# Will this change to a Trainium2 kernel pass its check?

The kernel runs 3 model parts in a row (beit, qwen317, starcoder3) on the 8 cores of one Trainium2 chip. It is written with Tile and Bass and kept as a source tree under src/, which a build step joins into one file. The check builds it, runs it in the instruction-level simulator with the race detector on, and compares the outputs with a reference. The source before the change passes.

## The change

~~~diff
--- a/src/sections/second.py
+++ b/src/sections/second.py
@@ -18,10 +18,10 @@
     mlp.turn_pe(k, Q, 1)
     mlp.down_pe(k, Q, 0, lambda: mlp.turn_pe(k, Q, 2))
     q_mlp.up_pe(k, 3)
-    q_mlp.up_pe(k, 4)
+    q_mlp.up_pe(k, 4, lambda: s_norm.sum_pe(k, 0))
     mlp.turn_pe(k, Q, 3)
-    s_norm.sum_pe(k, 0)
-    q_mlp.up_pe(k, 5, lambda: s_norm.total_pe(k, 0))
+    s_norm.total_pe(k, 0)
+    q_mlp.up_pe(k, 5)
     mlp.turn_pe(k, Q, 4)
     mlp.down_pe(k, Q, 1, lambda: mlp.turn_pe(k, Q, 5))
     s_mlp.up_pe(k, 0)
@@ -40,8 +40,8 @@
         q_mlp.up_act(k, u)
     mlp.down_act(k, Q, 0)
     q_mlp.up_act(k, 3)
+    s_norm.out_act(k, 0)
     q_mlp.up_act(k, 4)
-    s_norm.out_act(k, 0)
     s_norm.root_act(k, 0)
     k.warm("Silu", 6)
     q_mlp.up_act(k, 5)
@@ -69,9 +69,9 @@
     mlp.down_dve(k, Q, 0)
     mlp.order_dve(k, Q, 1)
     q_mlp.up_dve(k, 3)
+    s_norm.out_dve(k, 0)
     q_mlp.up_dve(k, 4)
     mlp.turn_dve(k, Q, 3)
-    s_norm.out_dve(k, 0)
     s_norm.moments_dve(k, 0)
     s_norm.norm_dve(k, 0)
     q_mlp.up_dve(k, 5)
~~~

## Review

The change moves the sum and total steps of s_norm on the PE queue and the out steps on the Act and DVE queues. This read asks what second.py issues per engine around those lines, before the change.

~~~text
$ cat -n src/sections/second.py | sed -n '1,80p'
1	from src.beit import tail as b_tail
2	from src.common import exchange, mlp, stream
3	from src.qwen import mlp as q_mlp
4	from src.qwen import oproj as q_oproj
5	from src.star import load as s_load
6	from src.star import mlp as s_mlp
7	from src.star import norm as s_norm
8	Q, S = q_mlp.M, s_mlp.M
9	FIRST_USED = ("q_hx0", "q_hx1", "m_tok", "s_hx0", "s_hx1", "s_bup", "q_recv", "q_y1T", "q_y1", "m_hid", "m_silu", "s_mom", "s_t", "s_h", "s_h_all", "s_wup", "s_wdown", "s_bd", "s_res", "s_part", "s_recv", "s_xa", "s_xb", "s_xr")
10	USED = (*FIRST_USED, "b_y0", "ident", "pick", "ones", "ones32", "twos32", "eps5", "eps6", "warm", "vecs2", "b_y0T", "q_recv_o", "q_h2T", "q_h2_all", "q_wgu", "q_wdown", "q_part", "q_x1T",
11	        "r_sq", "r_g", "r_tok", "r_rs")
12	def pe(k):
13	    q_mlp.up_pe(k, 0, lambda: q_oproj.sum_pe(k, 1))
14	    q_oproj.square_pe(k, 1)
15	    q_mlp.up_pe(k, 1)
16	    mlp.turn_pe(k, Q, 0)
17	    q_mlp.up_pe(k, 2)
18	    mlp.turn_pe(k, Q, 1)
19	    mlp.down_pe(k, Q, 0, lambda: mlp.turn_pe(k, Q, 2))
20	    q_mlp.up_pe(k, 3)
21	    q_mlp.up_pe(k, 4)
22	    mlp.turn_pe(k, Q, 3)
23	    s_norm.sum_pe(k, 0)
24	    q_mlp.up_pe(k, 5, lambda: s_norm.total_pe(k, 0))
25	    mlp.turn_pe(k, Q, 4)
26	    mlp.down_pe(k, Q, 1, lambda: mlp.turn_pe(k, Q, 5))
27	    s_mlp.up_pe(k, 0)
28	    s_mlp.up_pe(k, 1)
29	    s_norm.rows_pe(k, 0)
30	    mlp.turn_pe(k, S, 0)
31	    s_mlp.up_pe(k, 2, lambda: s_norm.sum_pe(k, 1))
32	    mlp.turn_pe(k, S, 1)
33	    s_norm.total_pe(k, 1)
34	    mlp.down_pe(k, S, 0, lambda: mlp.turn_pe(k, S, 2))
35	    s_norm.rows_pe(k, 1)
36	def act(k):
37	    q_oproj.rows_act(k, 1)
38	    k.warm("Silu", 3)
39	    for u in (0, 1, 2):
40	        q_mlp.up_act(k, u)
41	    mlp.down_act(k, Q, 0)
42	    q_mlp.up_act(k, 3)
43	    q_mlp.up_act(k, 4)
44	    s_norm.out_act(k, 0)
45	    s_norm.root_act(k, 0)
46	    k.warm("Silu", 6)
47	    q_mlp.up_act(k, 5)
48	    mlp.down_act(k, Q, 1)
49	    s_norm.rows_act(k, 0)
50	    k.warm("Gelu_apprx_tanh", 4)
51	    for u in (0, 1):
52	        s_mlp.up_act(k, u)
53	    s_norm.out_act(k, 1)
54	    s_mlp.up_act(k, 2)
55	    s_norm.root_act(k, 1)
56	    k.warm("Gelu_apprx_tanh", 5)
57	    mlp.down_act(k, S, 0)
58	    s_norm.rows_act(k, 1)
59	def dve(k):
60	    mlp.order_dve(k, Q, 0)
61	    q_oproj.rows_dve(k, 1)
62	    q_oproj.norm_dve(k, 1)
63	    q_mlp.up_dve(k, 0)
64	    q_mlp.up_dve(k, 1)
65	    mlp.turn_dve(k, Q, 0)
66	    q_mlp.up_dve(k, 2)
67	    mlp.turn_dve(k, Q, 1)
68	    mlp.turn_dve(k, Q, 2)
69	    mlp.down_dve(k, Q, 0)
70	    mlp.order_dve(k, Q, 1)
71	    q_mlp.up_dve(k, 3)
72	    q_mlp.up_dve(k, 4)
73	    mlp.turn_dve(k, Q, 3)
74	    s_norm.out_dve(k, 0)
75	    s_norm.moments_dve(k, 0)
76	    s_norm.norm_dve(k, 0)
77	    q_mlp.up_dve(k, 5)
78	    mlp.turn_dve(k, Q, 4)
79	    mlp.turn_dve(k, Q, 5)
80	    mlp.down_dve(k, Q, 1)
~~~

Lines 20 to 24, 42 to 45 and 71 to 76 hold the old orders on three queues; line 80 is not the end of second.py. This read asks how the file goes on and which other queues it fills.

~~~text
$ cat -n src/sections/second.py | sed -n '80,159p'
80	    mlp.down_dve(k, Q, 1)
81	    mlp.order_dve(k, S, 0)
82	    s_norm.order_dve(k, 0)
83	    mlp.turn_dve(k, S, 0)
84	    s_norm.out_dve(k, 1)
85	    mlp.turn_dve(k, S, 1)
86	    s_norm.moments_dve(k, 1)
87	    mlp.turn_dve(k, S, 2)
88	    s_norm.norm_dve(k, 1)
89	    mlp.down_dve(k, S, 0)
90	    s_norm.order_dve(k, 1)
91	    mlp.order_dve(k, S, 1)
92	def pool(k):
93	    q_oproj.norm_pool(k, 1)
94	    b_tail.rows_pool(k)
95	    mlp.down_pool(k, Q, 0)
96	    s_norm.norm_pool(k, 0)
97	    mlp.down_pool(k, Q, 1)
98	    s_norm.rows_pool(k, 0)
99	    s_mlp.bias_pool(k, 0)
100	    s_norm.norm_pool(k, 1)
101	    mlp.down_pool(k, S, 0)
102	    s_norm.rows_pool(k, 1)
103	    s_mlp.bias_pool(k, 1)
104	def sp(k):
105	    sp = k.nc.sync
106	    stream.issue(k, s_load.loads(k), s_load.WUP, s_load.WUP)
107	    for name, count in (("m_ed", 7), ("m_ea", 7), ("f_p", 6)):
108	        sp.wait_ge(k.sem[name], count)
109	    sp.nop().then_inc(k.sem["end2"], 1)
110	    exchange.first_waits(k, sp, {"y0_in": 5, "y1_in": 2})
111	    sp.nop().then_inc(k.sem["end2"], 1)
~~~

The orders on the three queues are known from second.py lines 12 to 91. This read asks what sum_pe, total_pe, out_act, out_dve, moments_dve and root_act read, write and wait on in the norm file of star.

~~~text
$ cat -n src/star/norm.py | sed -n '1,80p'
1	from src.common import exchange, rows
2	from src.common.consts import column
3	from src.common.counts import ROOT_STAR, STAT_STAR
4	from src.common.kit import ACT, ADD, FREE, MAX, MUL, SUB
5	from src.star.config import D, FT, WRAP
6	SEMS = ("f_p", "f_d", "f_sq", "f_x", "f_rows")
7	REMOTE = ("h3_in0", "h3_in1", "y1_in")
8	ROWS, RES = 256, 384
9	def sum_pe(k, a):
10	    nc, s = k.nc.tensor, k.sem
11	    nc.wait_ge(s[f"p_in{a}"], exchange.LANDED)
12	    nc.wait_ge(*((s["f_rows"], 2) if a else (s["root"], ROOT_STAR)))
13	    rows.add_up(k, k.bank(3), k.sb("q_recv")[:, a, :], WRAP).then_inc(s["f_p"], 1)
14	def out_dve(k, a):
15	    nc, s, y1 = k.nc.vector, k.sem, k.sb("q_y1T")[:, a, 0:256]
16	    nc.wait_ge(s["f_p"], 3 * a + 1)
17	    nc.tensor_tensor(y1, k.bank(3)[:, 0:256], k.sb("q_x1T")[:, a, :], ADD).then_inc(s["f_d"], 1)
18	    nc.wait_ge(s["f_d"], 9 * a + 1)
19	    tok = k.sb("r_tok")[:, a, :].rearrange("p (h s q) -> p s h q", h=2, q=16)
20	    halves = y1.rearrange("p (h n q) -> p h q n", h=2, q=16)
21	    nc.tensor_reduce(tok[:, 0, :, :], halves, axis=FREE, op=ADD)
22	    nc.wait_ge(s["f_sq"], a + 1)
23	    nc.tensor_reduce(tok[:, 1, :, :], k.sb("r_sq")[:, a, :].rearrange("p (h n q) -> p h q n", h=2, q=16), axis=FREE, op=ADD).then_inc(s["stat"], 1)
24	def out_act(k, a):
25	    nc, s = k.nc.scalar, k.sem
26	    nc.wait_ge(s["f_d"], 9 * a + 1)
27	    nc.activation(k.sb("r_sq")[:, a, :], k.sb("q_y1T")[:, a, 0:256], ACT.Square).then_inc(s["f_sq"], 1)
28	def order_dve(k, a):
29	    nc, s, y1 = k.nc.vector, k.sem, k.sb("q_y1T")[:, a, :]
30	    nc.tensor_copy(y1[:, 256:384], y1[:, 0:128]).then_inc(s["f_x"], 1)
31	    if a:
32	        nc.wait_ge(s["f_rows"], 2)
33	    nc.tensor_copy(k.sb("s_xa")[:].rearrange("p (t j q) -> p t j q", t=2, q=16), y1[:, 0:256].rearrange("p (j t q) -> p t j q", t=2, q=16))
34	    nc.wait_ge(s["f_x"], 2 * a + 1)
35	    nc.tensor_copy(k.sb("s_xb")[:].rearrange("p (t j q) -> p t j q", t=3, q=16), y1.rearrange("p (j t q) -> p t j q", t=3, q=16)).then_inc(s["f_x"], 1)
36	def rows_pe(k, a):
37	    nc, s, ps = k.nc.tensor, k.sem, k.bank_bf(3)
38	    nc.wait_ge(s["f_x"], 2 * a + 2)
39	    for n in range(5):
40	        src = k.sb("s_xa")[:, n * 128 : (n + 1) * 128] if n < 2 else k.sb("s_xb")[:, (n - 2) * 128 : (n - 1) * 128]
41	        t = nc.transpose(ps[:, n * 128 : (n + 1) * 128], src, k.sb("ident")[:])
42	    t.then_inc(s["f_p"], 1)
43	def total_pe(k, a):
44	    nc, s, tok = k.nc.tensor, k.sem, k.sb("r_tok")[:, a, :]
45	    nc.wait_ge(s["stat"], STAT_STAR + a + 1)
46	    nc.matmul(k.bank(3)[:, 256:288], k.sb("twos32")[:].to_broadcast([128, 128]), tok[:, 0:32], start=True, stop=False)
47	    nc.matmul(k.bank(3)[:, 256:288], k.sb("ones32")[:].to_broadcast([128, 128]), tok[:, 32:64], start=False, stop=True).then_inc(s["f_p"], 1)
48	def rows_act(k, a):
49	    nc, s = k.nc.scalar, k.sem
50	    nc.wait_ge(s["f_p"], 3 * a + 3)
51	    nc.activation(k.sb("q_y1")[:, a, :], k.bank_bf(3)[:, 0:ROWS], ACT.Copy).then_inc(s["f_rows"], 1)
52	    nc.activation(k.sb("s_xr")[:, a, :], k.bank_bf(3)[:, ROWS : ROWS + RES], ACT.Copy).then_inc(s["f_rows"], 1)
53	def rows_pool(k, a):
54	    k.nc.gpsimd.wait_ge(k.sem["f_rows"], 2 * a + 1)
55	    def place(rank):
56	        return k.y1_all[a * 128 + 16 * rank : a * 128 + 16 * rank + 16, :].rearrange("q (j c) -> j q c", j=8)
57	    exchange.to_first(k, [(place, k.sb("q_y1")[:, a, :])], "y1_in")
58	def moments_dve(k, a):
59	    nc, s, ps = k.nc.vector, k.sem, k.bank(3)
60	    mean, sq, var = (k.sb("s_mom")[:, a, n * 16 : (n + 1) * 16] for n in range(3))
61	    nc.wait_ge(s["f_p"], 3 * a + 2)
62	    nc.tensor_scalar(mean, ps[:, 256:272], 1.0 / D, 0.0, MUL, ADD).then_inc(s["f_d"], 1)
63	    nc.wait_ge(s["f_d"], 9 * a + 2)
64	    nc.tensor_tensor(sq, mean, mean, MUL).then_inc(s["f_d"], 1)
65	    nc.wait_ge(s["f_d"], 9 * a + 3)
66	    nc.scalar_tensor_tensor(var, ps[:, 272:288], 1.0 / D, sq, MUL, SUB).then_inc(s["f_d"], 1)
67	    nc.wait_ge(s["f_d"], 9 * a + 4)
68	    nc.tensor_scalar(var, var, 0.0, 0.0, MAX, ADD).then_inc(s["f_d"], 1)
69	def root_act(k, a):
70	    nc, s = k.nc.scalar, k.sem
71	    nc.wait_ge(s["f_d"], 9 * a + 5)
72	    nc.activation(k.sb("r_rs")[:, a, :], k.sb("s_mom")[:, a, 32:48], ACT.Sqrt, bias=k.sb("eps5")[:]).then_inc(s["root"], 1)
73	def norm_dve(k, a):
74	    nc, s, rs, y1 = k.nc.vector, k.sem, k.sb("r_rs")[:, a, :], k.sb("q_y1T")[:, a, 0:256]
75	    t, g, h = k.sb("s_t")[:, a, :], k.sb("r_g")[:, a, :], k.sb("s_h")[:, a, :]
76	    nc.tensor_tensor(rows.tiles(t), rows.tiles(y1), rows.each_tile(k.sb("s_mom")[:, a, 0:16], WRAP), SUB).then_inc(s["f_d"], 1)
77	    nc.wait_ge(s["root"], ROOT_STAR + a + 1)
78	    nc.reciprocal(rs, rs).then_inc(s["flip"], 1)
79	    nc.wait_ge(s["flip"], ROOT_STAR + a + 1)
80	    nc.wait_ge(s["f_d"], 9 * a + 6)
~~~

The change hands s_norm.sum_pe to q_mlp.up_pe as a callback at unit 4. This read asks at which point up_pe runs its callback, and which PSUM banks up_pe, up_act and up_dve use.

~~~text
$ cat -n src/qwen/mlp.py | sed -n '1,80p'
1	from src.common import stream
2	from src.common.kit import ACT, MUL
3	from src.common.mlp import CHUNK, CHUNKS, ordered
4	from src.qwen import load
5	from src.qwen.config import FT
6	class M:
7	    arrived, gathered, input, tiles, order = "h2_in", "q_h2_all", "q_hx", FT, 0
8	    down, down_load, part, recv = "q_wdown", load.WDOWN, "q_part", "q_recv"
9	    unit, half, first, chunks, sent = 0, 0, 0, 4, 32
10	def up_pe(k, u, halfway=None):
11	    nc, s, a, c = k.nc.tensor, k.sem, u // CHUNKS, u % CHUNKS
12	    if a == 0:
13	        stream.landed(k, nc, load.GATE_UP[2 * c])
14	        stream.landed(k, nc, load.GATE_UP[2 * c + 1])
15	    if u >= 2:
16	        nc.wait_ge(s["m_h"], u - 1)
17	    for j in range(FT):
18	        ordered(k, M, a, j)
19	        if halfway and j == FT // 2:
20	            halfway()
21	        ps = k.bank(u % 2).rearrange("p (n c) -> p n c", n=2)
22	        mm = nc.matmul(ps, k.sb(f"q_hx{a}")[:, j, :], k.sb("q_wgu")[:, c, :, j, :], start=j == 0, stop=j == FT - 1)
23	    mm.then_inc(s["m_u"], 1)
24	def up_act(k, u):
25	    nc, s = k.nc.scalar, k.sem
26	    nc.wait_ge(s["m_u"], u + 1)
27	    if u >= 2:
28	        nc.wait_ge(s["m_h"], u - 1)
29	    nc.activation(k.sb("m_silu")[:, u % 2, :], k.bank(u % 2)[:, 0:CHUNK], ACT.Silu).then_inc(s["m_s"], 1)
30	def up_dve(k, u):
31	    nc, s = k.nc.vector, k.sem
32	    nc.wait_ge(s["m_s"], u + 1)
33	    if u >= 2:
34	        nc.wait_ge(s["m_t"], u - 1)
35	    nc.tensor_tensor(k.sb("m_tok")[:, u % 2, :], k.bank(u % 2)[:, CHUNK : 2 * CHUNK], k.sb("m_silu")[:, u % 2, :], MUL).then_inc(s["m_h"], 1)
~~~

The change also moves s_norm.sum_pe ahead of mlp.turn_pe for unit 3. This read asks which tiles turn_pe, turn_dve, down_pe, down_act and down_dve of the common mlp file use and where their banks come from.

~~~text
$ cat -n src/common/mlp.py | sed -n '1,80p'
1	from src.common import exchange, stream
2	from src.common.kit import ACT, BF
3	CHUNKS, CHUNK = 3, 256
4	SEMS = ("m_o", "m_u", "m_s", "m_h", "m_t", "m_e", "m_d", "m_ed", "m_ea", "p_sent")
5	REMOTE = ("p_in0", "p_in1", "p_in2", "p_in3", "p_last")
6	ROWS = [("m_hid", (128, 2, 6, 128), BF), ("m_silu", (128, 2, CHUNK), BF)]
7	FIRST_BANK = 2
8	def order_dve(k, M, a):
9	    nc, s = k.nc.vector, k.sem
10	    nc.wait_ge(s[f"{M.arrived}{a}"], exchange.LANDED)
11	    if M.half and a:
12	        nc.wait_ge(s["p_sent"], M.sent)
13	    for g in range(M.tiles // 4):
14	        out = k.sb(f"{M.input}{a}")[:, 4 * g : 4 * g + 4, :].rearrange("p j (r q) -> p r j q", q=16)
15	        src = k.sb(M.gathered)[:, a, :, 64 * g : 64 * g + 64].rearrange("p r (j q) -> p r j q", q=16)
16	        nc.tensor_copy(out, src).then_inc(s["m_o"], 1)
17	def ordered(k, M, a, j):
18	    if j % 4 == 0:
19	        k.nc.tensor.wait_ge(k.sem["m_o"], M.order + M.tiles // 4 * a + j // 4 + 1)
20	def turn_pe(k, M, u):
21	    nc, s, n, a = k.nc.tensor, k.sem, M.unit + u, u // CHUNKS
22	    nc.wait_ge(s["m_h"], n + 1)
23	    nc.wait_ge(s["m_e"], n)
24	    if u % CHUNKS == 0:
25	        nc.wait_ge(s["m_ed"], (M.first + M.chunks * a) // 2)
26	    for m in range(2):
27	        t = nc.transpose(k.bank_bf(4)[:, m * 128 : (m + 1) * 128], k.sb("m_tok")[:, n % 2, m * 128 : (m + 1) * 128], k.sb("ident")[:])
28	    t.then_inc(s["m_t"], 1)
29	def turn_dve(k, M, u):
30	    nc, s, n, a, c = k.nc.vector, k.sem, M.unit + u, u // CHUNKS, u % CHUNKS
31	    nc.wait_ge(s["m_t"], n + 1)
32	    if c == 0 and M.half:
33	        nc.wait_ge(s["m_d"], M.before * (a + 1))
34	    nc.tensor_copy(k.sb("m_hid")[:, a, 2 * c : 2 * c + 2, :], k.bank_bf(4)[:, 0:CHUNK].rearrange("p (m t) -> p m t", m=2)).then_inc(s["m_e"], 1)
35	def down_pe(k, M, a, last_turn):
36	    nc, s = k.nc.tensor, k.sem
37	    for c in range(M.chunks):
38	        n = M.first + M.chunks * a + c
39	        if c >= 4:
40	            nc.wait_ge(s["m_ea" if c % 2 else "m_ed"], (n - 4) // 2 + 1)
41	        elif c == 0 and n:
42	            nc.wait_ge(s["m_ed"], n // 2)
43	            nc.wait_ge(s["m_ea"], n // 2)
44	        for m in range(6):
45	            if c == 0 and a == 0:
46	                stream.landed(k, nc, M.down_load + m)
47	            if c == 0 and m == 0:
48	                nc.wait_ge(s["m_e"], M.unit + CHUNKS * a + 2)
49	            if c == 0 and m == 4:
50	                last_turn()
51	                nc.wait_ge(s["m_e"], M.unit + CHUNKS * (a + 1))
52	            bank = FIRST_BANK if c == 0 else 4 + c % 4
53	            mm = nc.matmul(k.bank(bank), k.sb("m_hid")[:, a, m, :], k.sb(M.down)[:, m, c * 512 : (c + 1) * 512], start=m == 0, stop=m == 5)
54	        mm.then_inc(s["m_d"], 1)
55	def down_dve(k, M, a):
56	    empty(k, k.nc.vector, M, a, 0)
57	def down_act(k, M, a):
58	    empty(k, k.nc.scalar, M, a, 1)
59	def empty(k, engine, M, a, odd):
60	    s = k.sem
61	    if M.sent:
62	        engine.wait_ge(s["p_sent"], M.sent)
63	    for c in range(odd, M.chunks, 2):
64	        engine.wait_ge(s["m_d"], M.first + M.chunks * a + c + 1)
65	        out, ps = k.sb(M.part)[:, a, c * 512 : (c + 1) * 512], k.bank(4 + c % 4 if c else FIRST_BANK)
66	        if odd:
67	            engine.activation(out, ps, ACT.Copy).then_inc(s["m_ea"], 1)
68	        else:
69	            engine.tensor_copy(out, ps).then_inc(s["m_ed"], 1)
70	def down_pool_in_two(k, M, a):
71	    nc, s, n, half = k.nc.gpsimd, k.sem, M.first + M.chunks * a, M.chunks // 2
72	    for lo, hi, landed in ((0, half, f"p_in{M.half + a}"), (half, M.chunks, "p_last")):
73	        nc.wait_ge(s["m_ed"], n // 2 + (hi + 1) // 2)
74	        nc.wait_ge(s["m_ea"], n // 2 + hi // 2)
75	        at = slice(lo * 512, hi * 512)
76	        exchange.scatter(k, k.sb(M.recv)[:, a, at], k.sb(M.part)[:, a, at], "R (S q) c -> S (R q) c", landed, "p_sent")
77	def down_pool(k, M, a):
78	    nc, s, n = k.nc.gpsimd, k.sem, M.first + M.chunks * (a + 1)
79	    nc.wait_ge(s["m_ed"], n // 2)
80	    nc.wait_ge(s["m_ea"], n // 2)
~~~

The halfway callback runs at j equal to FT // 2 in up_pe, banks u % 2; turn_pe uses bank 4, and sum_pe bank 3, so sum_pe loses the m_h, m_e and m_ed waits of turn_pe. Hazards: bank 3 reuse, q_y1T or r_sq reuse, counts of stat, root, f_d and f_p, and a blocked queue. Who used bank 3 and r_sq before, in oproj?

~~~text
$ cat -n src/qwen/oproj.py | sed -n '1,80p'
1	from src.common import exchange, rows, stream
2	from src.common.consts import column
3	from src.common.counts import ROOT_QMLP, STAT_QMLP
4	from src.common.kit import ACT, ADD, FREE, MUL
5	from src.qwen import load
6	from src.qwen.config import D, FT
7	SEMS = ("x_o", "x_ed", "x_ea", "x_p", "x_d", "x_sq")
8	REMOTE = ("o_in0", "o_in1", "h2_in0", "h2_in1")
9	def pe(k, a, c0=0, c1=4):
10	    nc, s = k.nc.tensor, k.sem
11	    if a == 0 and c0 == 0:
12	        stream.landed(k, nc, load.WO)
13	    nc.wait_ge(s["q_me"], a + 1)
14	    if a:
15	        nc.wait_ge(s["x_ed"], 2)
16	        nc.wait_ge(s["x_ea"], 2)
17	    for c in range(c0, c1):
18	        if a == 0 and c < 2:
19	            nc.wait_ge(s["q_pe"], 1)
20	        for g in range(2):
21	            mm = nc.matmul(k.bank(4 + c), k.sb("q_mixT")[:, a, g, :], k.sb("q_wo")[:, g, c * 512 : (c + 1) * 512], start=g == 0, stop=g == 1)
22	        mm.then_inc(s["x_o"], 1)
23	def empty_dve(k, a):
24	    for c in (0, 2):
25	        k.nc.vector.wait_ge(k.sem["x_o"], 4 * a + c + 1)
26	        k.nc.vector.tensor_copy(k.sb("q_part")[:, a, c * 512 : (c + 1) * 512], k.bank(4 + c)).then_inc(k.sem["x_ed"], 1)
27	def empty_act(k, a):
28	    for c in (1, 3):
29	        k.nc.scalar.wait_ge(k.sem["x_o"], 4 * a + c + 1)
30	        k.nc.scalar.activation(k.sb("q_part")[:, a, c * 512 : (c + 1) * 512], k.bank(4 + c), ACT.Copy).then_inc(k.sem["x_ea"], 1)
31	def empty_pool(k, a):
32	    nc, s = k.nc.gpsimd, k.sem
33	    nc.wait_ge(s["x_ed"], 2 * a + 2)
34	    nc.wait_ge(s["x_ea"], 2 * a + 2)
35	    exchange.scatter(k, k.sb("q_recv_o")[:, a, :], k.sb("q_part")[:, a, :], "R (S q) c -> S (R q) c", f"o_in{a}", "p_sent")
36	def sum_pe(k, a):
37	    nc, s = k.nc.tensor, k.sem
38	    nc.wait_ge(s[f"o_in{a}"], exchange.LANDED)
39	    if a == 0:
40	        nc.wait_ge(s["q_ex"], 4)
41	    else:
42	        nc.wait_ge(s["root"], ROOT_QMLP + 1)
43	    rows.add_up(k, k.bank(3), k.sb("q_recv_o")[:, a, :], FT).then_inc(s["x_p"], 1)
44	def square_pe(k, a):
45	    nc, s = k.nc.tensor, k.sem
46	    nc.wait_ge(s["stat"], STAT_QMLP + a + 1)
47	    nc.matmul(k.bank(3)[:, 256:272], k.sb("ones32")[:].to_broadcast([128, 128]), k.sb("r_tok")[:, a, 0:16], start=True, stop=True).then_inc(s["x_p"], 1)
48	def rows_dve(k, a):
49	    nc, s, x1 = k.nc.vector, k.sem, k.sb("q_x1T")[:, a, :]
50	    nc.wait_ge(s["x_p"], 2 * a + 1)
51	    y0 = k.sb("b_y0T")[:, a, :].unsqueeze(1).to_broadcast([128, 2, 128])
52	    nc.tensor_tensor(x1.rearrange("p (n c) -> p n c", n=2), k.bank(3)[:, 0:256].rearrange("p (n c) -> p n c", n=2), y0, ADD).then_inc(s["x_d"], 1)
53	    nc.wait_ge(s["x_d"], 3 * a + 1)
54	    gain = rows.each_token(column(k, "qwen317_g_m", 0, FT), FT)
55	    nc.tensor_tensor(rows.tiles(k.sb("r_g")[:, a, 0:256]), rows.tiles(x1), gain, MUL).then_inc(s["x_d"], 1)
56	    nc.wait_ge(s["x_sq"], a + 1)
57	    nc.tensor_reduce(k.sb("r_tok")[:, a, 0:16], rows.by_token(k.sb("r_sq")[:, a, :]), axis=FREE, op=ADD).then_inc(s["stat"], 1)
58	def rows_act(k, a):
59	    nc, s = k.nc.scalar, k.sem
60	    nc.wait_ge(s["x_d"], 3 * a + 1)
61	    nc.activation(k.sb("r_sq")[:, a, :], k.sb("q_x1T")[:, a, :], ACT.Square).then_inc(s["x_sq"], 1)
62	    nc.wait_ge(s["x_p"], 2 * a + 2)
63	    nc.activation(k.sb("r_rs")[:, a, :], k.bank(3)[:, 256:272], ACT.Sqrt, bias=k.sb("eps6")[:], scale=1.0 / D).then_inc(s["root"], 1)
64	def norm_dve(k, a):
65	    nc, s, rs = k.nc.vector, k.sem, k.sb("r_rs")[:, a, :]
66	    nc.wait_ge(s["root"], ROOT_QMLP + a + 1)
67	    nc.reciprocal(rs, rs).then_inc(s["flip"], 1)
68	    nc.wait_ge(s["flip"], ROOT_QMLP + a + 1)
69	    nc.tensor_tensor(rows.tiles(k.sb("q_h2T")[:, a, :]), rows.tiles(k.sb("r_g")[:, a, 0:256]), rows.each_tile(rs, FT), MUL).then_inc(s["x_d"], 1)
70	def norm_pool(k, a):
71	    k.nc.gpsimd.wait_ge(k.sem["x_d"], 3 * a + 3)
72	    exchange.spread(k, k.sb("q_h2_all")[:, a, :, :], k.sb("q_h2T")[:, a, :], "R p c -> S p R c", f"h2_in{a}", "sent")
~~~

The counts ROOT_STAR and STAT_STAR decide which increments can meet the waits of sum_pe and total_pe. This read asks what values those names have in the counts file of common.

~~~text
$ cat -n src/common/counts.py | sed -n '1,60p'
1	SEMS = ("root", "flip", "stat", "sent", "first_sent", "end1", "end2", "end3", "end4", "end5")
2	ROOT_LN1, ROOT_LN2, ROOT_QIN, ROOT_QK, ROOT_QMLP, ROOT_STAR = 0, 5, 6, 8, 10, 12
3	STAT_LN1, STAT_LN2, STAT_QMLP, STAT_STAR = 0, 5, 6, 8
~~~

Counts 12 for ROOT_STAR and 8 for STAT_STAR came from counts.py; bank 3 is read in oproj.py lines 52 and 63 before. The names q_y1T, r_sq, r_tok, q_recv and q_x1T are read or written by the moved steps at norm.py lines 13 to 27. This grep asks where in src each of these names is placed and used.

~~~text
$ grep -rnE 'q_y1T|r_sq|r_tok|"q_recv"|q_x1T|twos32|ones32' src
src/qwen/mlp.py:8:    down, down_load, part, recv = "q_wdown", load.WDOWN, "q_part", "q_recv"
src/qwen/plan.py:18:    recv2, _ = stack(W2, ("q_recv", (128, 2, 2048), BF))
src/qwen/plan.py:24:    acts, end = stack(ACTS + 40_960, ("q_x1T", (128, 2, 256), F32), ("q_h2T", (128, 2, 256), BF), ("q_y1T", (128, 2, 384), BF), ("q_y1", (128, 2, 256), BF),
src/qwen/plan.py:25:                      *mlp.ROWS, ("r_sq", (128, 2, 256), F32), ("r_g", (128, 2, 384), F32), ("r_tok", (128, 2, 64), F32), ("r_rs", (128, 2, 16), F32),
src/qwen/oproj.py:47:    nc.matmul(k.bank(3)[:, 256:272], k.sb("ones32")[:].to_broadcast([128, 128]), k.sb("r_tok")[:, a, 0:16], start=True, stop=True).then_inc(s["x_p"], 1)
src/qwen/oproj.py:49:    nc, s, x1 = k.nc.vector, k.sem, k.sb("q_x1T")[:, a, :]
src/qwen/oproj.py:57:    nc.tensor_reduce(k.sb("r_tok")[:, a, 0:16], rows.by_token(k.sb("r_sq")[:, a, :]), axis=FREE, op=ADD).then_inc(s["stat"], 1)
src/qwen/oproj.py:61:    nc.activation(k.sb("r_sq")[:, a, :], k.sb("q_x1T")[:, a, :], ACT.Square).then_inc(s["x_sq"], 1)
src/sections/second.py:9:FIRST_USED = ("q_hx0", "q_hx1", "m_tok", "s_hx0", "s_hx1", "s_bup", "q_recv", "q_y1T", "q_y1", "m_hid", "m_silu", "s_mom", "s_t", "s_h", "s_h_all", "s_wup", "s_wdown", "s_bd", "s_res", "s_part", "s_recv", "s_xa", "s_xb", "s_xr")
src/sections/second.py:10:USED = (*FIRST_USED, "b_y0", "ident", "pick", "ones", "ones32", "twos32", "eps5", "eps6", "warm", "vecs2", "b_y0T", "q_recv_o", "q_h2T", "q_h2_all", "q_wgu", "q_wdown", "q_part", "q_x1T",
src/sections/second.py:11:        "r_sq", "r_g", "r_tok", "r_rs")
src/common/consts.py:16:            ("mask", (128, 128), BF), ("warm", (128, 8), F32), ("ones32", (128, 1), F32), ("twos32", (128, 1), F32), ("eps6", (128, 1), F32), ("eps5", (128, 1), F32)]
src/common/consts.py:42:    for name, value in (("eps6", 1e-6), ("eps5", 1e-5), ("ones", 1.0), ("ones32", 1.0), ("twos32", 2.0), ("spread", 0.0)):
src/star/norm.py:13:    rows.add_up(k, k.bank(3), k.sb("q_recv")[:, a, :], WRAP).then_inc(s["f_p"], 1)
src/star/norm.py:15:    nc, s, y1 = k.nc.vector, k.sem, k.sb("q_y1T")[:, a, 0:256]
src/star/norm.py:17:    nc.tensor_tensor(y1, k.bank(3)[:, 0:256], k.sb("q_x1T")[:, a, :], ADD).then_inc(s["f_d"], 1)
src/star/norm.py:19:    tok = k.sb("r_tok")[:, a, :].rearrange("p (h s q) -> p s h q", h=2, q=16)
src/star/norm.py:23:    nc.tensor_reduce(tok[:, 1, :, :], k.sb("r_sq")[:, a, :].rearrange("p (h n q) -> p h q n", h=2, q=16), axis=FREE, op=ADD).then_inc(s["stat"], 1)
src/star/norm.py:27:    nc.activation(k.sb("r_sq")[:, a, :], k.sb("q_y1T")[:, a, 0:256], ACT.Square).then_inc(s["f_sq"], 1)
src/star/norm.py:29:    nc, s, y1 = k.nc.vector, k.sem, k.sb("q_y1T")[:, a, :]
src/star/norm.py:44:    nc, s, tok = k.nc.tensor, k.sem, k.sb("r_tok")[:, a, :]
src/star/norm.py:46:    nc.matmul(k.bank(3)[:, 256:288], k.sb("twos32")[:].to_broadcast([128, 128]), tok[:, 0:32], start=True, stop=False)
src/star/norm.py:47:    nc.matmul(k.bank(3)[:, 256:288], k.sb("ones32")[:].to_broadcast([128, 128]), tok[:, 32:64], start=False, stop=True).then_inc(s["f_p"], 1)
src/star/norm.py:74:    nc, s, rs, y1 = k.nc.vector, k.sem, k.sb("r_rs")[:, a, :], k.sb("q_y1T")[:, a, 0:256]
~~~

plan.py lines 18 to 25 place the tiles. This read asks which tiles of this plan lie around the bytes of q_y1T and r_sq.

~~~text
$ cat -n src/qwen/plan.py | sed -n '1,60p'
1	from src.common import mlp
2	from src.common.arena import stack
3	from src.common.kit import BF, F32
4	from src.common.layout import ACTS, TAIL, W1, W2
5	def plan():
6	    weights, end = stack(W2, ("q_wqkv", (128, 16, 512), BF), ("q_wo", (128, 2, 2048), BF), ("q_wgu", (128, 3, 2, 16, 256), BF), ("q_wdown", (128, 6, 2048), BF))
7	    assert end == ACTS
8	    early, end = stack(TAIL, ("q_ss", (16, 2), F32), ("q_ss_all", (128, 2), F32), ("q_cs", (128, 2, 2, 64), BF), ("q_gn", (128, 2, 128), BF))
9	    attn, end = stack(ACTS + 20_480, ("q_un", (128, 2, 512), F32), ("q_rope", (128, 4, 3, 64), F32), ("q_qk", (128, 2, 3, 128), BF), ("q_qkT", (128, 2, 3, 128), BF))
10	    assert end == ACTS + 30_720
11	    attn2, end = stack(ACTS + 34_816, ("q_junk", (128, 3, 128), BF), ("q_v", (128, 2, 128), BF), ("q_p", (128, 2, 2, 256), BF), ("q_pT", (128, 2, 4, 128), BF),
12	                       ("q_small", (128, 64), F32))
13	    assert end <= ACTS + 40_960
14	    attn3, end = stack(ACTS + 45_568, ("b_hg", (128, 2, 256), BF), ("q_mixT", (128, 2, 2, 128), BF))
15	    attn4, end = stack(ACTS + 49_152, ("q_tab", (128, 2, 4, 3, 64), F32))
16	    recv, end = stack(W1 + 35_328, ("q_recv_o", (128, 2, 2048), BF))
17	    assert end == W2
18	    recv2, _ = stack(W2, ("q_recv", (128, 2, 2048), BF))
19	    wide, _ = stack(ACTS, ("q_h_all", (128, 2, 8, 256), BF), ("q_h2_all", (128, 2, 8, 256), BF))
20	    turned = stack(ACTS + 8_192, ("q_hT0", (128, 16, 128), BF))[0] + stack(ACTS + 30_720, ("q_hT1", (128, 16, 128), BF))[0]
21	    inputs, _ = stack(ACTS + 28_672, ("q_hx0", (128, 16, 128), BF), ("q_hx1", (128, 16, 128), BF))
22	    tok, _ = stack(TAIL + 64, ("m_tok", (128, 2, 256), BF))
23	    part, _ = stack(ACTS, ("q_part", (128, 2, 2048), BF))
24	    acts, end = stack(ACTS + 40_960, ("q_x1T", (128, 2, 256), F32), ("q_h2T", (128, 2, 256), BF), ("q_y1T", (128, 2, 384), BF), ("q_y1", (128, 2, 256), BF),
25	                      *mlp.ROWS, ("r_sq", (128, 2, 256), F32), ("r_g", (128, 2, 384), F32), ("r_tok", (128, 2, 64), F32), ("r_rs", (128, 2, 16), F32),
26	                      ("s_mom", (128, 2, 48), F32), ("s_h", (128, 2, 384), BF))
27	    assert end <= ACTS + 58_880, end - ACTS
28	    return weights + early + attn + attn2 + attn3 + attn4 + recv + recv2 + wide + turned + inputs + tok + part + acts
~~~

plan.py puts q_y1T at ACTS + 44_032 and r_sq at ACTS + 50_688, by the sizes on lines 24 and 25. This grep asks which lines outside norm.py name f_p, f_d, f_sq, f_x, f_rows or p_in0.

~~~text
$ grep -rnE '"(f_p|f_d|f_sq|f_x|f_rows|p_in0|p_in)|p_in\{' src
src/sections/second.py:107:    for name, count in (("m_ed", 7), ("m_ea", 7), ("f_p", 6)):
src/common/mlp.py:5:REMOTE = ("p_in0", "p_in1", "p_in2", "p_in3", "p_last")
src/common/mlp.py:72:    for lo, hi, landed in ((0, half, f"p_in{M.half + a}"), (half, M.chunks, "p_last")):
src/common/mlp.py:81:    exchange.scatter(k, k.sb(M.recv)[:, a, :], k.sb(M.part)[:, a, :], "R (S q) c -> S (R q) c", f"p_in{M.half + a}", "p_sent")
src/star/norm.py:6:SEMS = ("f_p", "f_d", "f_sq", "f_x", "f_rows")
src/star/norm.py:11:    nc.wait_ge(s[f"p_in{a}"], exchange.LANDED)
src/star/norm.py:12:    nc.wait_ge(*((s["f_rows"], 2) if a else (s["root"], ROOT_STAR)))
src/star/norm.py:13:    rows.add_up(k, k.bank(3), k.sb("q_recv")[:, a, :], WRAP).then_inc(s["f_p"], 1)
src/star/norm.py:16:    nc.wait_ge(s["f_p"], 3 * a + 1)
src/star/norm.py:17:    nc.tensor_tensor(y1, k.bank(3)[:, 0:256], k.sb("q_x1T")[:, a, :], ADD).then_inc(s["f_d"], 1)
src/star/norm.py:18:    nc.wait_ge(s["f_d"], 9 * a + 1)
src/star/norm.py:22:    nc.wait_ge(s["f_sq"], a + 1)
src/star/norm.py:26:    nc.wait_ge(s["f_d"], 9 * a + 1)
src/star/norm.py:27:    nc.activation(k.sb("r_sq")[:, a, :], k.sb("q_y1T")[:, a, 0:256], ACT.Square).then_inc(s["f_sq"], 1)
src/star/norm.py:30:    nc.tensor_copy(y1[:, 256:384], y1[:, 0:128]).then_inc(s["f_x"], 1)
src/star/norm.py:32:        nc.wait_ge(s["f_rows"], 2)
src/star/norm.py:34:    nc.wait_ge(s["f_x"], 2 * a + 1)
src/star/norm.py:35:    nc.tensor_copy(k.sb("s_xb")[:].rearrange("p (t j q) -> p t j q", t=3, q=16), y1.rearrange("p (j t q) -> p t j q", t=3, q=16)).then_inc(s["f_x"], 1)
src/star/norm.py:38:    nc.wait_ge(s["f_x"], 2 * a + 2)
src/star/norm.py:42:    t.then_inc(s["f_p"], 1)
src/star/norm.py:47:    nc.matmul(k.bank(3)[:, 256:288], k.sb("ones32")[:].to_broadcast([128, 128]), tok[:, 32:64], start=False, stop=True).then_inc(s["f_p"], 1)
src/star/norm.py:50:    nc.wait_ge(s["f_p"], 3 * a + 3)
src/star/norm.py:51:    nc.activation(k.sb("q_y1")[:, a, :], k.bank_bf(3)[:, 0:ROWS], ACT.Copy).then_inc(s["f_rows"], 1)
src/star/norm.py:52:    nc.activation(k.sb("s_xr")[:, a, :], k.bank_bf(3)[:, ROWS : ROWS + RES], ACT.Copy).then_inc(s["f_rows"], 1)
src/star/norm.py:54:    k.nc.gpsimd.wait_ge(k.sem["f_rows"], 2 * a + 1)
src/star/norm.py:61:    nc.wait_ge(s["f_p"], 3 * a + 2)
src/star/norm.py:62:    nc.tensor_scalar(mean, ps[:, 256:272], 1.0 / D, 0.0, MUL, ADD).then_inc(s["f_d"], 1)
src/star/norm.py:63:    nc.wait_ge(s["f_d"], 9 * a + 2)
src/star/norm.py:64:    nc.tensor_tensor(sq, mean, mean, MUL).then_inc(s["f_d"], 1)
src/star/norm.py:65:    nc.wait_ge(s["f_d"], 9 * a + 3)
src/star/norm.py:66:    nc.scalar_tensor_tensor(var, ps[:, 272:288], 1.0 / D, sq, MUL, SUB).then_inc(s["f_d"], 1)
src/star/norm.py:67:    nc.wait_ge(s["f_d"], 9 * a + 4)
src/star/norm.py:68:    nc.tensor_scalar(var, var, 0.0, 0.0, MAX, ADD).then_inc(s["f_d"], 1)
src/star/norm.py:71:    nc.wait_ge(s["f_d"], 9 * a + 5)
src/star/norm.py:76:    nc.tensor_tensor(rows.tiles(t), rows.tiles(y1), rows.each_tile(k.sb("s_mom")[:, a, 0:16], WRAP), SUB).then_inc(s["f_d"], 1)
src/star/norm.py:80:    nc.wait_ge(s["f_d"], 9 * a + 6)
src/star/norm.py:81:    nc.tensor_tensor(rows.tiles(t), rows.tiles(t), rows.each_tile(rs, WRAP), MUL).then_inc(s["f_d"], 1)
src/star/norm.py:82:    nc.wait_ge(s["f_d"], 9 * a + 7)
src/star/norm.py:86:    op.then_inc(s["f_d"], 1)
src/star/norm.py:87:    nc.wait_ge(s["f_d"], 9 * a + 8)
(46 lines in all)
~~~

Outside norm.py, f_p is named in second.py line 107. second.py line 106 issues the loads of s_load.loads. This read asks which credits the loads of star use, since those counts could shift against the moved steps.

~~~text
$ cat -n src/star/load.py | sed -n '1,50p'
1	from src.beit.load import rows
2	from src.common.mlp import CHUNK, CHUNKS
3	from src.qwen.load import END as QWEN_END
4	WUP = QWEN_END
5	LATE = WUP + CHUNKS
6	BUP = LATE + 1
7	BDOWN = BUP + 1
8	WDOWN = BDOWN + 1
9	END = WDOWN + 2 * CHUNKS
10	LAST = 23
11	def loads(k):
12	    out, up = [], rows(k, "starcoder3_w_up")
13	    for c in range(CHUNKS):
14	        at = slice(c * CHUNK, (c + 1) * CHUNK)
15	        out.append((k.sb("s_wup")[:, 0:LAST, at], up[:, 0:LAST, at], (("u_m", 4), ("h2_in0", 16))))
16	    out.append((k.sb("s_wup")[:, LAST, :], up[:, LAST, :], (("x_p", 3),)))
17	    out.append((k.sb("s_bup")[0:1, :], k.ins["starcoder3_b_up"][:].unsqueeze(0), (("m_o", 8),)))
18	    bias = k.ins["starcoder3_b_down"][:].rearrange("(j c) -> j c", j=8)
19	    out.append((k.sb("s_bd")[:], bias.unsqueeze(1).to_broadcast([8, 16, 384]), None))
20	    down = rows(k, "starcoder3_w_down")
21	    windows = (("m_u", 4), ("p_in0", 16)), (("m_u", 5),), (("m_u", 6),)
22	    for m in range(2 * CHUNKS):
23	        out.append((k.sb("s_wdown")[:, m, :], down[:, m, :], windows[m // 2]))
24	    assert len(out) == END - WUP
25	    return out
~~~

star/load.py credits include m_u, p_in0, m_o and x_p. How does the changed kernel come out in the check?

## Verdict

1. sum_pe(0) moves into up_pe(4) at j equal to FT // 2, before turn_pe(3); total_pe(0) precedes up_pe(5); out_act(0) and out_dve(0) precede their unit 4 steps.
2. Blocked queue, the weightiest risk: sum_pe waits p_in0 (norm.py 11), sent by down_pool(0), which needs down_dve(0) and down_act(0), both ahead. out_dve needs f_p 1, out_act f_d 1, and out_dve then f_sq 1. turn_pe(3) needs m_h 4 from up_dve(3), ahead of out_dve, so total_pe gets stat 9. up_act(4) needs m_u 5, up_pe(5) m_h 4, turn_pe(4) m_h 5. No cycle.
3. Bank 3: sum_pe still waits root 12, raised by oproj.py 63 after the reads of bank 3; stat orders line 17's read before total_pe. up_pe(4) accumulates in bank 0, turn_pe uses bank 4.
4. Bytes: q_y1T at ACTS + 44_032, r_sq at ACTS + 50_688; m_hid ends at 49_664, m_silu at 50_688, m_tok is at TAIL + 64.
5. Counts: f_p 1, 2, f_d 1, f_sq 1 and stat 9 keep their incrementing engine and order. Load credits (star/load.py 15 to 21) on m_u and p_in0 are unchanged.

Forecast: passes.

## The check

~~~text
tile_stack_beit_qwen317_starcoder3.py: 37 modules, 1742 lines
Relative error of output 0 in the simulator: 3.366e-03
Relative error of output 1 in the simulator: 4.791e-03
Relative error of output 2 in the simulator: 5.373e-03
1 passed
~~~

## What the pass rests on

The check printed a pass, so the forecast held, but the pass alone does not show what carries the moved steps. norm.py line 16 is the wait in out_dve on f_p before line 17 reads bank 3, which sum_pe fills at line 13. Does the changed kernel fail when that wait is taken away for a 0 and kept for a 1?

out_dve(0) now stands right after up_dve(3), while sum_pe(0) runs in the middle of up_pe(4). At that place on the DVE queue nothing ahead of out_dve waits for unit 4, so the f_p 1 wait of norm.py line 16 orders the write of bank 3 columns 0 to 256 by sum_pe before the read of line 17. Without it for a 0, the read should be unordered with that write, and the race detector should stop the run with a RaceCondition on PSUM.

~~~diff
--- a/src/star/norm.py
+++ b/src/star/norm.py
@@ -13,7 +13,8 @@
     rows.add_up(k, k.bank(3), k.sb("q_recv")[:, a, :], WRAP).then_inc(s["f_p"], 1)
 def out_dve(k, a):
     nc, s, y1 = k.nc.vector, k.sem, k.sb("q_y1T")[:, a, 0:256]
-    nc.wait_ge(s["f_p"], 3 * a + 1)
+    if a:
+        nc.wait_ge(s["f_p"], 3 * a + 1)
     nc.tensor_tensor(y1, k.bank(3)[:, 0:256], k.sb("q_x1T")[:, a, :], ADD).then_inc(s["f_d"], 1)
     nc.wait_ge(s["f_d"], 9 * a + 1)
     tok = k.sb("r_tok")[:, a, :].rearrange("p (h s q) -> p s h q", h=2, q=16)
~~~

The run should likely show a PSUM bank conflict on bank 3 of PSUM between a matmul of sum_pe(0) on the tensor engine and the DVE read in out_dve(0).

~~~text
tile_stack_beit_qwen317_starcoder3.py: 37 modules, 1743 lines
E   concourse.bass_interp.WorkerRaceCondition: Worker process crashed during simulation: 2 (exit code 1), 5 (exit code 1), 6 (exit code 1), 8 (exit code 1)
E   Worker 2 raised bass_rust.PsumBankConflict: PSUM bank conflict (core 1): PE WRITE(psum_all) and the earlier DVE READ(psum_all) both use PSUM bank 3, partitions 0-31, and nothing orders them: the earlier instruction is DVE instruction #206 and engine PE is only synchronized with DVE instructions through #204. Two engines may not access one 2048-byte PSUM bank within the same 32-partition quadrant at the same time, reads included and whether or not their bytes overlap (here partitions 0-127 on DVE and 0-127 on PE): the bank is one single-ported RAM per partition and the hardware does not arbitrate. On trn2 the NEFF runs to completion and NRT reports TRAINIUM_NC_ERROR_TYPE_PSUM_COLLISION (NRT_EXEC_COMPLETED_WITH_ERR, code 1004), a colliding read can return corrupted data and a colliding Activation or DVE write is mostly dropped; measured for every pairing of a PE write, an Activation read or write and a DVE read or write in one block, clean across quadrants and across banks. Order the two with a semaphore wait, or put them on different banks. (neuron-cc's scheduler fences such pairs
E   Prior Instruction I-2713 : DVE TensorTensor out=[dt.bfloat16@timed_kernel/q_y1T_194_set:[[768, 128], [1, 256]]] in=[dt.float32@psum_all_set+1536:[[4096, 128], [1, 256]], dt.float32@timed_kernel/q_x1T_192_set:[[512, 128], [1, 256]]] op=AluOpType.add  update:S[f_d]++1 layer=timed_kernel
E   Current Instruction I-2321 :  PE Matmult wait:S[root]>=12 out=[dt.float32@psum_all_set+1536:[[4096, 128], [1, 16]]] in=[dt.bfloat16@timed_kernel/pick_97_set:[[16, 128], [1, 16]], dt.bfloat16@timed_kernel/q_recv_183_set:[[4096, 128], [1, 128]]] start_tensor_calc=True stop_tensor_calc=True tile_size=(128, 128) tile_position=(0, 0)  layer=timed_kernel
E   Prior READ AP: PhysicalAccessPattern(ap=[[4096, 128], [1, 256]], offset=1536, dtype=dt.float32, dynamic_ap_info=None, memref='psum_all', memsetref='psum_all_set', shape_register=None, bass_ap=None)
E   Current WRITE AP: PhysicalAccessPattern(ap=[[4096, 128], [1, 16]], offset=1536, dtype=dt.float32, dynamic_ap_info=None, memref='psum_all', memsetref='psum_all_set', shape_register=None, bass_ap=None)
E   Prior Instruction Traceback:
E     File "test_sim_stack_beit_qwen317_starcoder3.py", line 1161, in test_tile_stack_beit_qwen317_starcoder3
E       _rtest()
E     File "test_sim_stack_beit_qwen317_starcoder3.py", line 867, in test_tile_stack_beit_qwen317_starcoder3
E       _ret = tile_stack_beit_qwen317_starcoder3_kernel(tc, ins, outs)
E     File "src/main.py:64, in tile_stack_beit_qwen317_starcoder3_kernel
E       sections_second__dve(k)
E     File "src/sections/second.py:72, in sections_second__dve
E       star_norm__out_dve(k, 0)
E     File "src/star/norm.py:18, in star_norm__out_dve
E       nc.tensor_tensor(y1, k.bank(3)[:, 0:256], k.sb("q_x1T")[:, a, :], common_kit__ADD).then_inc(s["f_d"], 1)
E   Current Instruction Traceback:
E     File "test_sim_stack_beit_qwen317_starcoder3.py", line 1161, in test_tile_stack_beit_qwen317_starcoder3
E       _rtest()
E     File "test_sim_stack_beit_qwen317_starcoder3.py", line 867, in test_tile_stack_beit_qwen317_starcoder3
E       _ret = tile_stack_beit_qwen317_starcoder3_kernel(tc, ins, outs)
E     File "src/main.py:62, in tile_stack_beit_qwen317_starcoder3_kernel
E       sections_second__pe(k)
E     File "src/sections/second.py:21, in sections_second__pe
E       qwen_mlp__up_pe(k, 4, lambda: star_norm__sum_pe(k, 0))
E     File "src/qwen/mlp.py:20, in qwen_mlp__up_pe
E       halfway()
E     File "src/sections/second.py:21, in <lambda>
E       qwen_mlp__up_pe(k, 4, lambda: star_norm__sum_pe(k, 0))
E     File "src/star/norm.py:13, in star_norm__sum_pe
E       common_rows__add_up(k, k.bank(3), k.sb("q_recv")[:, a, :], star_config__WRAP).then_inc(s["f_p"], 1)
E     File "src/common/rows.py:3, in common_rows__add_up
E       mm = k.nc.tensor.matmul(ps[:, n * 16 : (n + 1) * 16], recv[:, n * 128 : (n + 1) * 128], k.sb("pick")[:], start=True, stop=True)
E   (The other workers' errors are in this exception's `raised`, and on stderr.)
1 failed
~~~

## Why

In src/star/norm.py, sum_pe(0) on the PE queue writes bank 3 and raises f_p; out_dve(0) on the DVE queue waits for f_p 1 before it reads that bank, adds q_x1T and writes q_y1T. The change moves both calls in src/sections/second.py and keeps this wait. With it the changed kernel passed. With it removed for a 0, Worker 2 raised PsumBankConflict on bank 3: the DVE read is the earlier instruction, a matmul of sum_pe(0) the current one, and nothing orders them. The runs do not isolate the other waits, such as p_in0, root and stat, or the new queue orders.

To carry away: before the change and in the version that passed, out_dve(0) reads bank 3 behind f_p 1, and taking that wait from the passing version left PE's write and DVE's read unordered.

Read before the verdict: src/sections/second.py:1-80, src/sections/second.py:80-159, src/star/norm.py:1-80, src/qwen/mlp.py:1-80, src/common/mlp.py:1-80, src/qwen/oproj.py:1-80, src/common/counts.py:1-60, src/qwen/plan.py:1-60, src/star/load.py:1-50.
